# Will this change to a Trainium2 kernel pass its check?

The kernel runs 3 model parts in a row (persimmon, moonl, qwen317) on the 8 cores of one Trainium2 chip. It is written with Tile and Bass and kept as a source tree under src/, which a build step joins into one file. The check builds it, runs it in the instruction-level simulator with the race detector on, and compares the outputs with a reference. The source before the change passes.

## The change

~~~diff
--- a/src/common/tables.py
+++ b/src/common/tables.py
@@ -6,18 +6,20 @@
 OUT_OF_SIGHT = -1e30
 SEL = 80
 SWAP = 2 * P + 2 * SEL + 16
-def build(job):
-    nc, m = job.nc, job.mem
+def load(job):
     table = np.zeros((P, 3 * P + 2 * SEL + 16), np.float32)
     table[:, :P] = np.eye(P)
     table[:, P : 2 * P] = np.where(np.arange(P)[:, None] >= np.arange(P)[None, :], 0.0, OUT_OF_SIGHT)
     table[np.arange(P), 2 * P + SEL + np.arange(P) % 16] = 1.0
     table[np.arange(P), SWAP + (np.arange(P) ^ 32)] = 1.0
-    source = nc.inline_tensor(table, name="tables")
+    source = job.nc.inline_tensor(table, name="tables")
+    batch = Batch(job, job.act, "tables_landed")
+    batch.load(job.mem.table32[:], source[:, :])
+    job.table_landed = batch.landed()
+def cast(job):
+    m = job.mem
     job.touch(m.table32, m.table16)
-    batch = Batch(job, job.act, "tables_landed")
-    batch.load(m.table32[:], source[:, :])
-    hold(job.dve, batch.landed())
+    hold(job.dve, job.table_landed)
     job.tables_ready = job.V.tick(job.dve.tensor_copy(m.table16[:], m.table32[:]))
     job.ident = m.table16[:, :P]
     job.causal = m.table16[:, P : 2 * P]
--- a/src/persimmon/attention.py
+++ b/src/persimmon/attention.py
@@ -2,7 +2,7 @@
 from src.persimmon.config import HEAD, HEADS
 class View:
     prefix, heads, chunks, chunks_a_step = "p_", HEADS, 4, 1
-    fillers = {0: 3, 1: 2, 2: 2, 3: 2, 4: 2, 5: 1, 6: 1}
+    fillers = {0: 2, 1: 1, 4: 10, 5: 1, 6: 1}
     def __init__(self, job):
         self.job, self.mem = job, job.mem
         self.operands = [job.mem.qkT], [job.mem.v], [job.mem.wo]
--- a/src/persimmon/norm_in.py
+++ b/src/persimmon/norm_in.py
@@ -28,7 +28,7 @@
     hold(job.act, job.norm_cols_ready)
     block = lambda k: src[:].rearrange("p (c k) -> p k c", k=BLOCKS)[:, k, :]
     gain, bias = (lambda k: m.norm_cols[:, 0, k : k + 1]), (lambda k: m.norm_cols[:, 1, k : k + 1])
-    marks, _ = flip_rows(job, block, ROWS, BLOCKS, banks, out, gain, bias, (normed,))
+    marks, _ = flip_rows(job, block, ROWS, BLOCKS, banks, out, gain, bias, (normed, job.tables_ready))
     job.result([out], marks)
 def arrange(job, half):
     m, marks = job.mem, []
--- a/src/persimmon/opening.py
+++ b/src/persimmon/opening.py
@@ -15,9 +15,9 @@
                 plan.load_own_rows(job, half, j, batch)
         self.own = [[b.landed()] for b in batches]
         plan.load_inputs(job)
-        tables.build(job)
-        self.rows = Batch(job, job.act, "rows_landed")
-        plan.load_rows(job, self.rows)
+        tables.load(job)
+        self.rows, self.angles = Batch(job, job.act, "rows_landed"), Batch(job, job.act, "angles_landed")
+        plan.load_rows(job, self.rows, self.angles)
         job.act.preload_act_table_set("natural_log_exp_and_others")
         norms.constants(job)
         job.v_marks, job.qkT_marks = [None] * 6, [None] * 6
@@ -26,12 +26,13 @@
         job, m = self.job, self.mem
         normed = norm_in.norm_half(job, half, self.own[half])
         if not half:
+            tables.cast(job)
             norm_in.columns(job)
         job.pe_ready = job.tables_ready
         norm_in.flip_half(job, half, normed, m.banks[4:6] if half else m.banks[6:8])
     def spread(self, vectors):
         tables.vectors(self.job, vectors)
-        spread_rows(self.job, self.rows.landed(), self.mem.banks[2:4])
+        spread_rows(self.job, self.rows.landed(), self.angles.landed(), self.mem.banks[2:4])
         turn_tables(self.job)
     def arrange(self, half):
         marks = norm_in.arrange(self.job, half)
@@ -49,9 +50,11 @@
         self.rotation.finish(self.sets[t])
     def flip(self, t, bank):
         self.rotation.flip(t, self.sets[t], self.mem.banks[bank])
-    def projections(self, tiles):
+    def projections(self, tiles, vectors):
         for t in tiles:
             self.all(t)
+            if t == 0:
+                self.spread(vectors)
             if t == 1:
                 self.arrange(1)
             self.begin(t)
--- a/src/persimmon/plan.py
+++ b/src/persimmon/plan.py
@@ -74,7 +74,7 @@
             w = ins[f"persimmon_w_{n}"].rearrange("(p k) c -> p k c", k=16)
             ks = slice(8 * part, 8 * part + 8)
             job.wqkv_marks[part].append(load(m.wqkv[:, j, ks, :], w[:, ks, :]))
-def load_rows(job, batch):
+def load_rows(job, batch, angles):
     m, ins, at = job.mem, job.ins, 0
     job.touch(m.small_rows, m.angles)
     for n in ("b_q", "b_k", "b_v", "g_qn", "g_kn"):
@@ -82,7 +82,7 @@
         batch.load(m.small_rows[:, at : at + src.shape[1]], src)
         at += src.shape[1]
     for j, n in enumerate(("cos", "sin")):
-        batch.load(m.angles[:, j], ins[f"persimmon_{n}"].rearrange("(t p) c -> p t c", p=128))
+        angles.load(m.angles[:, j], ins[f"persimmon_{n}"].rearrange("(t p) c -> p t c", p=128))
 def load_weights(job, after):
     m, ins, load = job.mem, job.ins, job.stream.load
     job.touch(m.wo, m.wup, m.wdn)
--- a/src/persimmon/rotate.py
+++ b/src/persimmon/rotate.py
@@ -5,7 +5,7 @@
 Op, Act = mybir.AluOpType, mybir.ActivationFunctionType
 AX = mybir.AxisListType
 PARTS = ((slice(0, TURN), slice(TURN, 2 * TURN), -1.0), (slice(TURN, 2 * TURN), slice(0, TURN), 1.0))
-def spread_rows(job, landed, banks):
+def spread_rows(job, landed, angles_landed, banks):
     m, pe = job.mem, job.pe
     job.touch(m.ones, m.small_rows, m.qkv_bias, m.head_gain, *(b.pair for b in banks))
     job.ones_ready = job.V.tick(job.dve.memset(m.ones[:], 1.0))
@@ -18,11 +18,12 @@
     job.act.activation(m.qkv_bias[:, 512:], banks[1].f32[:, :256], Act.Copy)
     gains = m.head_gain[:].rearrange("p j e -> p (j e)")
     banks[1].free = job.A.tick(job.act.activation(gains, banks[1].f32[:, 256:384], Act.Copy))
-    job.spread_marks = [banks[0].free, banks[1].free, landed]
+    job.spread_marks = [banks[0].free, banks[1].free]
+    job.angles_landed = angles_landed
 def tables(job):
     m, pool, G = job.mem, job.pool, job.G
     job.touch(m.turn_a, m.turn_b, m.angles, m.head_gain)
-    hold(pool, *job.spread_marks)
+    hold(pool, *job.spread_marks, job.angles_landed)
     cos, sin = m.angles[:, 0], m.angles[:, 1]
     for j, scale in ((0, SCALE), (1, 1.0)):
         every = lambda cut: m.head_gain[:, j, cut].unsqueeze(1).broadcast_to([128, TILES, cut.stop - cut.start])
--- a/src/schedule.py
+++ b/src/schedule.py
@@ -34,9 +34,8 @@
             opening.norm(1)
         x.gather(m.first1[:], m.flipped1[:])
     with job.section():
-        opening.spread(p_plan.VECTORS + m_plan.VECTORS + q_plan.VECTORS)
         opening.arrange(0)
-        opening.projections(range(5))
+        opening.projections(range(5), p_plan.VECTORS + m_plan.VECTORS + q_plan.VECTORS)
         steps = p_attention.begin(job).tiles(range(6), sender(job))
         advance(steps, 2)
         opening.all(5)
~~~

## Review

The diff moves opening.spread from before opening.arrange(0) into projections, after self.all(t) for t equal to 0, and moves tables.cast into norm. In src/persimmon/opening.py, the file of those hunks, in what order do all, begin, finish, flip and arrange run?

~~~text
$ cat -n src/persimmon/opening.py | sed -n '1,75p'
1	from src.common import norms, tables
2	from src.common.stream import Batch
3	from src.persimmon import norm_in, plan
4	from src.persimmon.qkv import project
5	from src.persimmon.rotate import Rotation, spread_rows
6	from src.persimmon.rotate import tables as turn_tables
7	class Opening:
8	    def __init__(self, job):
9	        m = self.mem = job.mem
10	        self.job = job
11	        job.touch(m.rows0, m.rows1)
12	        batches = [Batch(job, engine, f"own_rows{half}") for half, engine in enumerate((job.sp, job.act))]
13	        for j in range(3):
14	            for half, batch in enumerate(batches):
15	                plan.load_own_rows(job, half, j, batch)
16	        self.own = [[b.landed()] for b in batches]
17	        plan.load_inputs(job)
18	        tables.build(job)
19	        self.rows = Batch(job, job.act, "rows_landed")
20	        plan.load_rows(job, self.rows)
21	        job.act.preload_act_table_set("natural_log_exp_and_others")
22	        norms.constants(job)
23	        job.v_marks, job.qkT_marks = [None] * 6, [None] * 6
24	        self.rotation, self.sets, self.full, self.flipped = Rotation(job), {}, {}, {}
25	    def norm(self, half):
26	        job, m = self.job, self.mem
27	        normed = norm_in.norm_half(job, half, self.own[half])
28	        if not half:
29	            norm_in.columns(job)
30	        job.pe_ready = job.tables_ready
31	        norm_in.flip_half(job, half, normed, m.banks[4:6] if half else m.banks[6:8])
32	    def spread(self, vectors):
33	        tables.vectors(self.job, vectors)
34	        spread_rows(self.job, self.rows.landed(), self.mem.banks[2:4])
35	        turn_tables(self.job)
36	    def arrange(self, half):
37	        marks = norm_in.arrange(self.job, half)
38	        if half:
39	            plan.load_weights(self.job, marks[-2:])
40	            plan.load_bias_rows(self.job)
41	        self.flipped.update(dict.fromkeys(range(3 * half, 3 * half + 3), marks))
42	    def banks(self, t):
43	        return (self.mem.banks[7], self.mem.banks[6]) if t == 5 else (self.mem.banks[t % 3], self.mem.banks[3 + t % 3])
44	    def all(self, t):
45	        self.full[t] = project(self.job, t, self.flipped[t], *self.banks(t))
46	    def begin(self, t):
47	        self.sets[t] = self.rotation.begin(t, self.full[t], *self.banks(t))
48	    def finish(self, t):
49	        self.rotation.finish(self.sets[t])
50	    def flip(self, t, bank):
51	        self.rotation.flip(t, self.sets[t], self.mem.banks[bank])
52	    def projections(self, tiles):
53	        for t in tiles:
54	            self.all(t)
55	            if t == 1:
56	                self.arrange(1)
57	            self.begin(t)
58	            if t:
59	                self.finish(t - 1)
60	            if t > 1:
61	                self.flip(t - 2, 6 + t % 2)
62	    def close(self, bank):
63	        tables.columns(self.job, self.mem.banks[bank])
64	        self.job.result([self.mem.hT], [self.sets[5].flipped])
~~~

opening.py line 43 gives tile 0 banks 0 and 3, and line 34 gives spread_rows banks 2 and 3; the order question is answered by lines 52 to 61, but what the callees use is not shown. Line 4 imports project from qkv. What does project leave in the second bank, and does it need bank.free or a spread result?

~~~text
$ cat -n src/persimmon/qkv.py | sed -n '1,50p'
1	from src.common.order import hold
2	from src.persimmon.config import BLOCKS, COLS
3	def project(job, t, flipped, qk_bank, v_bank):
4	    m, pe = job.mem, job.pe
5	    job.touch(m.hT, m.wqkv, qk_bank.pair, v_bank.pair)
6	    hold(pe, qk_bank.free, v_bank.free)
7	    for k in range(BLOCKS):
8	        hold(pe, flipped[k])
9	        if k % 8 == 0:
10	            hold(pe, *job.wqkv_marks[k // 8])
11	        rows, first, last = m.hT[:, k, 128 * t : 128 * t + 128], k == 0, k == BLOCKS - 1
12	        pe.matmul(qk_bank.f32, rows, m.wqkv[:, 0:2, k, :], start=first, stop=last)
13	        end = pe.matmul(v_bank.f32[:, :COLS], rows, m.wqkv[:, 2, k, :], start=first, stop=last)
14	    return job.P.tick(end)
~~~

Tile 0 and spread_rows meet in bank 3 (opening.py 43 and 34). Line 5 imports Rotation and spread_rows from rotate. Which parts of its two banks does spread_rows write, on what does it wait, and when does Rotation.begin read the banks of tile 0?

~~~text
$ cat -n src/persimmon/rotate.py | sed -n '1,75p'
1	from concourse import mybir
2	from src.common.norms import inverse_root
3	from src.common.order import Ring, hold
4	from src.persimmon.config import EPS, HEAD, SCALE, TILES, TURN
5	Op, Act = mybir.AluOpType, mybir.ActivationFunctionType
6	AX = mybir.AxisListType
7	PARTS = ((slice(0, TURN), slice(TURN, 2 * TURN), -1.0), (slice(TURN, 2 * TURN), slice(0, TURN), 1.0))
8	def spread_rows(job, landed, banks):
9	    m, pe = job.mem, job.pe
10	    job.touch(m.ones, m.small_rows, m.qkv_bias, m.head_gain, *(b.pair for b in banks))
11	    job.ones_ready = job.V.tick(job.dve.memset(m.ones[:], 1.0))
12	    hold(pe, job.ones_ready, landed)
13	    pe.matmul(banks[0].f32, m.ones[:1, :], m.small_rows[:, :512], start=True, stop=True)
14	    full = job.P.tick(pe.matmul(banks[1].f32[:, :384], m.ones[:1, :], m.small_rows[:, 512:], start=True, stop=True))
15	    hold(job.dve, full)
16	    banks[0].free = job.V.tick(job.dve.tensor_copy(m.qkv_bias[:, :512], banks[0].f32))
17	    hold(job.act, full)
18	    job.act.activation(m.qkv_bias[:, 512:], banks[1].f32[:, :256], Act.Copy)
19	    gains = m.head_gain[:].rearrange("p j e -> p (j e)")
20	    banks[1].free = job.A.tick(job.act.activation(gains, banks[1].f32[:, 256:384], Act.Copy))
21	    job.spread_marks = [banks[0].free, banks[1].free, landed]
22	def tables(job):
23	    m, pool, G = job.mem, job.pool, job.G
24	    job.touch(m.turn_a, m.turn_b, m.angles, m.head_gain)
25	    hold(pool, *job.spread_marks)
26	    cos, sin = m.angles[:, 0], m.angles[:, 1]
27	    for j, scale in ((0, SCALE), (1, 1.0)):
28	        every = lambda cut: m.head_gain[:, j, cut].unsqueeze(1).broadcast_to([128, TILES, cut.stop - cut.start])
29	        rest = slice(2 * TURN, HEAD)
30	        for to, other, sign in PARTS:
31	            pool.tensor_tensor(m.turn_a[:, :, j, to], cos, every(to), Op.mult)
32	            last = G.tick(pool.tensor_tensor(m.turn_b[:, :, j, to], sin, every(other), Op.mult))
33	            hold(pool, last)
34	            last = G.tick(pool.tensor_scalar(m.turn_b[:, :, j, to], m.turn_b[:, :, j, to], sign * scale, None, Op.mult))
35	        last = G.tick(pool.tensor_copy(m.turn_a[:, :, j, rest], every(rest)))
36	        if scale != 1.0:
37	            hold(pool, last)
38	            last = G.tick(pool.tensor_scalar(m.turn_a[:, :, j, :], m.turn_a[:, :, j, :], scale, None, Op.mult))
39	    job.turn_ready = last
40	class Scratch:
41	    def __init__(self, m, i):
42	        self.qk, self.turned, self.squares = (getattr(m, f"{n}{i}") for n in ("qk", "turned", "squares"))
43	        self.crossed, self.qkr, self.sums = (getattr(m, f"{n}{i}") for n in ("crossed", "qkr", "qk_sums"))
44	        self.squared = self.reduced = self.summed = self.flipped = self.ready = None
45	class Rotation:
46	    def __init__(self, job):
47	        self.job, self.sets = job, Ring([Scratch(job.mem, i) for i in range(2)])
48	    def begin(self, t, full, qk_bank, v_bank):
49	        job, m, s = self.job, self.job.mem, self.sets.next()
50	        dve, act, pool = job.dve, job.act, job.pool
51	        job.touch(m.qkv_bias, m.v, m.turn_a, m.turn_b, qk_bank.pair, v_bank.pair)
52	        job.touch(s.qk, s.turned, s.squares, s.crossed)
53	        hold(dve, full, s.squared, s.summed, *job.spread_marks)
54	        flat = s.qk[:].rearrange("p h e -> p (h e)")
55	        qk = qk_bank.free = job.V.tick(dve.tensor_tensor(flat, qk_bank.f32, m.qkv_bias[:, :512], Op.add))
56	        hold(act, qk, s.reduced)
57	        s.squared = job.A.tick(act.activation(s.squares[:], s.qk[:], Act.Square))
58	        v_bank.free = job.V.tick(dve.tensor_tensor(m.v[:, t, :], v_bank.f32[:, :256], m.qkv_bias[:, 512:], Op.add))
59	        job.v_marks[t] = v_bank.free
60	        four = lambda ap: ap.rearrange("p (j h) e -> p j h e", j=2)
61	        spread = lambda ap: ap.unsqueeze(2).broadcast_to([128, 2, 4, ap.shape[-1]])
62	        hold(pool, qk, job.turn_ready, s.ready)
63	        turned = job.G.tick(pool.tensor_tensor(four(s.turned[:]), four(s.qk[:]), spread(m.turn_a[:, t]), Op.mult))
64	        for to, other, _ in PARTS:
65	            crossed = four(s.crossed[:, :, to])
66	            last = job.G.tick(pool.tensor_tensor(crossed, four(s.qk[:, :, other]), spread(m.turn_b[:, t, :, to]), Op.mult))
67	        hold(pool, turned, last)
68	        both = s.turned[:, :, : 2 * TURN]
69	        s.summed = job.G.tick(pool.tensor_tensor(both, both, s.crossed[:], Op.add))
70	        return s
71	    def finish(self, s):
72	        job, dve = self.job, self.job.dve
73	        sums, scale = s.sums[:, :8], s.sums[:, 8:]
74	        job.touch(s.sums, s.qkr, s.squares, s.turned)
75	        hold(dve, s.squared)
~~~

project writes its second bank through COLS columns (qkv.py 13) and waits on free marks; spread_rows writes 384 columns of its second bank and waits on ones and landed; begin reads 256 columns of it (rotate.py 58). Where are banks, f32 and pair defined, and do banks 0 to 7 stand for separate memory?

~~~text
$ grep -rnE 'banks\b.*=|\.pair\b|\bf32\b.*=|class Bank|def touch|COLS\b.*=|table32|table16|def section|def result|\bfree = None' src
src/qwen317/project.py:8:    job.touch(m.h3T, m.wqkv3, m.qk3, m.v3, m.turned3, m.crossed3, m.junk3, m.qkr3, m.stats3, m.turn3, m.pick, bank.pair)
src/qwen317/enter.py:9:    job.touch(m.x3, m.h3, m.stats3, m.table16)
src/qwen317/enter.py:13:        job.touch(bank.pair)
src/qwen317/enter.py:16:        read = job.P.tick(pe.matmul(bank.f32[:n, :], chosen, stacked[:, cut], start=True, stop=True))
src/qwen317/enter.py:31:    job.touch(m.h3, m.h3T, m.table16, m.vec_cols, bank.pair)
src/qwen317/prepare.py:7:    job.touch(m.kcache, m.table16)
src/qwen317/prepare.py:10:        job.touch(bank.pair)
src/qwen317/attend.py:13:    job.touch(m.qkr3, m.spread_q, m.kcache, m.junk3, m.stats3, m.table16, bank.pair, flip_bank.pair)
src/qwen317/attend.py:25:        last = pe.matmul(bank.f32[:ROWS, :], m.spread_q[:, b, :], m.kcache[:, b, :], start=b == 0, stop=b == SEQUENCES - 1)
src/qwen317/attend.py:36:    bank.free = job.A.tick(act.activation(m.p3[:], bank.f32[:ROWS, :], Act.Exp, bias=s(8), accum_out=s(9)))
src/qwen317/attend.py:45:    job.touch(m.p3, m.spread_p, m.vcache, m.mix3, m.mixr3, m.mixT3, m.v3, m.stats3, m.table16, bank.pair, flip_bank.pair)
src/moonl/tail.py:4:def rows_out(job, half, banks, only=None):
src/moonl/mlp.py:9:        self.job, self.banks = job, m.ring(0, 1, 2, 3)
src/moonl/mlp.py:18:            slot, fulls, banks = self.silus.next(), [], [self.banks.next() for _ in range(2)]
src/moonl/mlp.py:20:                job.touch(bank.pair, slot.t)
src/moonl/mlp.py:24:                    last = pe.matmul(bank.f32[:, :width], w, tokens[:, :, k, :], start=k == 0, stop=k == BLOCKS - 1)
src/moonl/mlp.py:27:            banks[0].free = job.A.tick(act.activation(slot.t[:, :width], banks[0].f32[:, :width], Act.Silu))
src/moonl/mlp.py:33:            banks[1].free = slot.free = job.V.tick(dve.tensor_tensor(out, gate, up, Op.mult))
src/moonl/project.py:17:    job.touch(m.turn2_0, m.turn2_1, m.wide_angles, m.table16, bank.pair)
src/moonl/project.py:28:        self.job, self.banks, self.swap_banks = job, m.ring(0, 1, 2, 3), m.ring(4, 5)
src/moonl/project.py:34:        job.touch(bank.pair)
src/moonl/project.py:37:            last = pe.matmul(bank.f32[:, :width], weights(k), source(k), start=k == 0, stop=k == blocks - 1)
src/moonl/project.py:49:        job.touch(m.wq2, m.qnT, m.qrT, m.table16, m.turn2_0, m.turn2_1, m.qraw, m.qt, m.qx)
src/moonl/project.py:60:            bank.free = job.A.tick(act.activation(dst, by_core(bank.f32[:, :width]), Act.Copy, scale=SCALE))
src/moonl/project.py:63:        job.touch(swapped.pair)
src/moonl/project.py:65:        done = job.P.tick(pe.matmul(swapped.f32[:, :width], swap(job), raw, start=True, stop=True))
src/moonl/project.py:101:            job.touch(bank.pair)
src/moonl/project.py:104:                last = pe.matmul(bank.f32[:, :256], m.latp[:, k, t, :], values[:, k, :, PLAIN:], start=k == 0, stop=k == LATENT_BLOCKS - 1)
src/moonl/enter.py:28:    job.touch(own, m.wkv, lat, room, spin, m.own_angles, bank.pair)
src/moonl/enter.py:31:        last = pe.matmul(bank.f32[:n, :448], own[:, k, :], m.wkv[:, k, :], start=k == 0, stop=k == BLOCKS - 1)
src/moonl/enter.py:34:    squared = job.A.tick(act.activation(lat[:n, :LATENT], bank.f32[:n, :LATENT], Act.Square, accum_out=room[:n, 2:3]))
src/moonl/enter.py:51:    job.touch(lat, m.table16, m.vec_cols, flip_bank.pair)
src/schedule.py:99:        banks = m.ring(0, 1, 2, 3)
src/schedule.py:147:            projection.banks, projection.swap_banks = m.ring(0, 1, 7), m.ring(4)
src/schedule.py:201:    banks, q_banks, flip_bank = m.ring(0, 1, 2, 3), m.ring(0, 1, 2, 3), m.banks[4]
src/common/flip.py:4:def flip_rows(job, block, rows, blocks, banks, out, gain, bias=None, wait=()):
src/common/flip.py:6:    job.touch(job.mem.table16)
src/common/flip.py:10:        job.touch(bank.pair)
src/common/products.py:4:def partial_sums(job, banks, rows, blocks, weights, chunks, out, wait=(), tokens=128):
src/common/products.py:9:        job.touch(bank.pair)
(100 lines in all)
~~~

The lines printed do not define bank, f32 or pair, because the list stopped at 40 of 100. They show m.ring and m.banks as members of job.mem. Where are ring, pair, the bank class, touch and section defined, and where is COLS set?

~~~text
$ grep -rnE 'def ring|def touch|def section|def result|class .*(Bank|Mem|Batch|Ring|Job)|self\.(pair|f32|banks) =|\.f32 =|self\.f32|self\.pair|^(.*, )?COLS.* =|def (hold|landed|vectors|advance)|self\.banks\b' src
src/moonl/mlp.py:9:        self.job, self.banks = job, m.ring(0, 1, 2, 3)
src/moonl/mlp.py:18:            slot, fulls, banks = self.silus.next(), [], [self.banks.next() for _ in range(2)]
src/moonl/project.py:28:        self.job, self.banks, self.swap_banks = job, m.ring(0, 1, 2, 3), m.ring(4, 5)
src/moonl/project.py:33:        bank = self.banks.next()
src/moonl/project.py:100:            bank = self.banks.next()
src/common/arena.py:7:class Bank:
src/common/arena.py:9:        self.pair = pair
src/common/arena.py:10:        self.f32 = pair[:, 512 * half : 512 * half + 512]
src/common/arena.py:11:        self.b16 = self.f32.bitcast(BF16)
src/common/arena.py:17:        self.pairs = [nc.alloc_psum_tensor(f"pair{i}", [128, 1024], F32) for i in range(4)]
src/common/arena.py:18:        self.banks = [Bank(self.pairs[i // 2], i % 2) for i in range(8)]
src/common/arena.py:32:    def ring(self, *numbers):
src/common/arena.py:33:        return Ring(self.banks[i] for i in numbers)
src/common/stream.py:14:class Batch:
src/common/stream.py:20:    def landed(self):
src/common/tables.py:29:def vectors(job, names):
src/common/order.py:12:def hold(engine, *marks):
src/common/order.py:16:class Ring:
src/common/job.py:6:class Job:
src/common/job.py:19:    def section(self):
src/common/job.py:27:    def touch(self, *tensors):
src/common/job.py:32:    def result(self, tensors, marks):
src/common/attend.py:13:def advance(steps, n):
src/persimmon/config.py:3:COLS = HEADS * HEAD
src/persimmon/opening.py:45:        self.full[t] = project(self.job, t, self.flipped[t], *self.banks(t))
src/persimmon/opening.py:47:        self.sets[t] = self.rotation.begin(t, self.full[t], *self.banks(t))
src/persimmon/mlp.py:9:        self.job, self.banks = job, m.ring(0, 1, 2, 3)
src/persimmon/mlp.py:17:            bank, slot = self.banks.next(), self.relus.next()
~~~

By arena.py lines 7 to 18 and 33, f32 is half of a pair, and eight banks come from four pairs, so bank 3 is the second half of pair1 and is the same memory for project and spread_rows. Does the arena let placed tensors share bytes?

~~~text
$ cat -n src/common/arena.py | sed -n '1,60p'
1	from concourse import mybir
2	from src.common.order import Ring
3	F32, BF16 = mybir.dt.float32, mybir.dt.bfloat16
4	SIZE = {F32: 4, BF16: 2}
5	BASE = 16512
6	BYTES = 212736
7	class Bank:
8	    def __init__(self, pair, half):
9	        self.pair = pair
10	        self.f32 = pair[:, 512 * half : 512 * half + 512]
11	        self.b16 = self.f32.bitcast(BF16)
12	        self.free = None
13	class Arena:
14	    def __init__(self, nc):
15	        self.nc, self.placed, self.mem = nc, [], {}
16	        self.slab = nc.alloc_sbuf_tensor("slab", [128, BYTES], mybir.dt.uint8)
17	        self.pairs = [nc.alloc_psum_tensor(f"pair{i}", [128, 1024], F32) for i in range(4)]
18	        self.banks = [Bank(self.pairs[i // 2], i % 2) for i in range(8)]
19	    def place(self, name, shape, dtype, at, phases):
20	        size = SIZE[dtype]
21	        for n in shape[1:]:
22	            size *= n
23	        assert at % 32 == 0 and at + size <= BYTES, (name, at, size)
24	        for other, lo, hi, first, last in self.placed:
25	            apart = at >= hi or lo >= at + size or phases[0] > last or first > phases[1]
26	            assert apart, f"{name} at {at}+{size} meets {other} at {lo}..{hi}"
27	        self.placed.append((name, at, at + size, *phases))
28	        self.mem[name] = self.nc.alloc_sbuf_tensor_at(name, list(shape), dtype, offset=BASE + at)
29	        return self.mem[name]
30	    def __getattr__(self, name):
31	        return self.__dict__["mem"][name]
32	    def ring(self, *numbers):
33	        return Ring(self.banks[i] for i in numbers)
~~~

The list of definitions gives job.py lines 6, 19, 27 and 32: Job, section, touch and result. The diff moves touch of table32 after its load, and spread between project and begin. What do touch and section do?

~~~text
$ cat -n src/common/job.py | sed -n '1,60p'
1	from contextlib import contextmanager
2	from src.common.arena import Arena
3	from src.common.exchange import Exchange
4	from src.common.order import Clock, hold
5	from src.common.stream import Stream
6	class Job:
7	    def __init__(self, tc, ins, outs):
8	        self.tc, self.nc, self.ins, self.outs = tc, tc.nc, ins, outs
9	        nc = tc.nc
10	        self.pe, self.dve, self.act, self.pool, self.sp = nc.tensor, nc.vector, nc.scalar, nc.gpsimd, nc.sync
11	        self.P, self.V, self.A, self.G = (Clock(tc, f"{n}_count") for n in ("pe", "dve", "act", "pool"))
12	        self.mem = Arena(nc)
13	        self.early, self.late = tc.alloc_semaphore("section_open"), tc.alloc_semaphore("section_result")
14	        self.stream = Stream(self, depth=12)
15	        self.exchange = Exchange(self)
16	        self.rank, self.rank_on_act = self.sp.partition_id(), self.act.partition_id()
17	        self.done, self.results = None, []
18	    @contextmanager
19	    def section(self):
20	        self.done, self.results = {(self.early, 1): [], (self.late, 1): []}, []
21	        with self.tc.tile_critical(done=self.done):
22	            self.pe.nop().then_inc(self.early, 1)
23	            yield
24	            hold(self.pool, *self.results)
25	            self.pool.nop().then_inc(self.late, 1)
26	        self.done = None
27	    def touch(self, *tensors):
28	        listed = self.done[self.early, 1]
29	        for t in tensors:
30	            if all(t.name != x.name for x in listed):
31	                listed.append(t[:])
32	    def result(self, tensors, marks):
33	        self.done[self.late, 1] += [t[:] for t in tensors]
34	        self.results += marks
~~~

stream.py line 14 is the Batch class, and the diff creates a fresh Batch named angles_landed and stores a landed mark before use. How does Batch count its loads, which semaphore does it take, and does landed taken early give the same count as landed taken late?

~~~text
$ cat -n src/common/stream.py | sed -n '1,60p'
1	from src.common.order import Mark, hold
2	class Stream:
3	    def __init__(self, job, depth):
4	        self.job, self.depth, self.count = job, depth, 0
5	        self.sems = [job.tc.alloc_semaphore(f"load{i}") for i in range(depth)]
6	    def load(self, dst, src, after=()):
7	        sp, lap, sem = self.job.sp, self.count // self.depth, self.sems[self.count % self.depth]
8	        if lap:
9	            sp.wait_ge(sem, 16 * lap)
10	        hold(sp, *after)
11	        sp.dma_start(dst, src).then_inc(sem, 16)
12	        self.count += 1
13	        return Mark(sem, 16 * lap + 16)
14	class Batch:
15	    def __init__(self, job, engine, name):
16	        self.engine, self.sem, self.count = engine, job.tc.alloc_semaphore(name), 0
17	    def load(self, dst, src):
18	        self.engine.dma_start(dst, src).then_inc(self.sem, 16)
19	        self.count += 1
20	    def landed(self):
21	        return Mark(self.sem, 16 * self.count)
~~~

table32 placement is not in arena.py, which asserts disjoint bytes per phase in place; touch only lists tensors of the open section; Batch owns one semaphore, and landed counts sixteen per load issued so far. The diff has a hunk in src/schedule.py. Do Opening and norm(0) share one section, and what precedes and follows projections?

~~~text
$ cat -n src/schedule.py | sed -n '1,66p'
1	from src.common.attend import advance, finish
2	from src.moonl import attention as m_attention
3	from src.moonl import config as m_config
4	from src.moonl import enter as m_enter
5	from src.moonl import middle as m_middle
6	from src.moonl import mlp as m_mlp
7	from src.moonl import plan as m_plan
8	from src.moonl import project as m_project
9	from src.moonl import tail as m_tail
10	from src.persimmon import attention as p_attention
11	from src.persimmon import middle as p_middle
12	from src.persimmon import mlp as p_mlp
13	from src.persimmon import opening as p_opening
14	from src.persimmon import plan as p_plan
15	from src.persimmon import tail as p_tail
16	from src.qwen317 import attend as q_attend
17	from src.qwen317 import enter as q_enter
18	from src.qwen317 import finish as q_finish
19	from src.qwen317 import plan as q_plan
20	from src.qwen317 import prepare as q_prepare
21	from src.qwen317 import project as q_project
22	def numbered(m, name, numbers):
23	    return [getattr(m, f"{name}{i}") for i in numbers]
24	def sender(job):
25	    return lambda tile: getattr(job.mem, f"send{tile % 3}")
26	def persimmon_opening(job):
27	    m, x = job.mem, job.exchange
28	    with x.block([m.first0[:], m.first1[:]], sends=2):
29	        with job.section():
30	            opening = p_opening.Opening(job)
31	            opening.norm(0)
32	        x.gather(m.first0[:], m.flipped0[:])
33	        with job.section():
34	            opening.norm(1)
35	        x.gather(m.first1[:], m.flipped1[:])
36	    with job.section():
37	        opening.spread(p_plan.VECTORS + m_plan.VECTORS + q_plan.VECTORS)
38	        opening.arrange(0)
39	        opening.projections(range(5))
40	        steps = p_attention.begin(job).tiles(range(6), sender(job))
41	        advance(steps, 2)
42	        opening.all(5)
43	        m_plan.load_projections(job, [opening.full[5]])
44	        opening.begin(5)
45	        advance(steps, 1)
46	        opening.finish(4)
47	        opening.flip(3, 7)
48	        advance(steps, 2)
49	        opening.flip(4, 7)
50	        advance(steps, 1)
51	        opening.finish(5)
52	        advance(steps, 2)
53	        opening.flip(5, 7)
54	        opening.close(7)
55	    return opening.own, steps
56	def persimmon_attention_up(job, own, steps):
57	    m, x = job.mem, job.exchange
58	    received = numbered(m, "recv", range(6))
59	    if True:
60	        for t in range(6):
61	            if t == 4:
62	                with job.section():
63	                    advance(steps, 1)
64	                    normed = p_middle.norm_rows(job, 0, own[0], m.ring(0, 1, 7))
65	                    p_middle.flip_half(job, 0, normed, (m.banks[0], m.banks[1]))
66	                x.gather(m.gathered0[:], m.flipped0[:])
~~~

The diff adds job.tables_ready to the wait of flip_rows in norm_in.py, and moves the table cast behind norm_half(0), so a read of table16 or of tables_ready before the cast is open. Does norm_half or columns use the table, and what waits does the half-0 flip now have?

~~~text
$ cat -n src/persimmon/norm_in.py | sed -n '1,55p'
1	from concourse import mybir
2	from src.common.flip import flip_rows
3	from src.common.norms import layer_stats
4	from src.common.order import hold
5	from src.persimmon.config import BLOCKS, EPS
6	Op, Act = mybir.AluOpType, mybir.ActivationFunctionType
7	ROWS = 48
8	ON_ACT = (2, 5, 8, 11, 14)
9	def columns(job):
10	    m = job.mem
11	    job.touch(m.norm_cols16, m.norm_cols)
12	    hold(job.dve, *job.norm_cols_marks)
13	    job.norm_cols_ready = job.V.tick(job.dve.tensor_copy(m.norm_cols[:], m.norm_cols16[:]))
14	def norm_half(job, half, arrived):
15	    m, dve = job.mem, job.dve
16	    x, out = getattr(m, f"rows{half}"), getattr(m, f"normed{half}")
17	    job.touch(x, out, m.room)
18	    hold(dve, *arrived)
19	    parts = [x[:, 512 * i : 512 * i + 512] for i in range(4)]
20	    mean, scale, ready = layer_stats(job, parts, EPS, m.room[:ROWS, :])
21	    hold(dve, ready)
22	    return job.V.tick(dve.tensor_scalar(out[:], x[:], mean, scale, Op.subtract, Op.mult))
23	def flip_half(job, half, normed, banks):
24	    m = job.mem
25	    src, out = getattr(m, f"normed{half}"), getattr(m, f"flipped{half}")
26	    job.touch(src, m.norm_cols)
27	    hold(job.dve, job.norm_cols_ready)
28	    hold(job.act, job.norm_cols_ready)
29	    block = lambda k: src[:].rearrange("p (c k) -> p k c", k=BLOCKS)[:, k, :]
30	    gain, bias = (lambda k: m.norm_cols[:, 0, k : k + 1]), (lambda k: m.norm_cols[:, 1, k : k + 1])
31	    marks, _ = flip_rows(job, block, ROWS, BLOCKS, banks, out, gain, bias, (normed,))
32	    job.result([out], marks)
33	def arrange(job, half):
34	    m, marks = job.mem, []
35	    src = getattr(m, f"first{half}")
36	    job.touch(m.hT)
37	    for k in range(BLOCKS):
38	        dst = m.hT[:, k, 384 * half : 384 * half + 384].rearrange("p (t r i) -> p r t i", t=3, r=8)
39	        part = src[:, :, k, :].rearrange("p r (t i) -> p r t i", i=16)
40	        if k in ON_ACT:
41	            marks.append(job.A.tick(job.act.activation(dst, part, Act.Copy)))
42	        else:
43	            marks.append(job.V.tick(job.dve.tensor_copy(dst, part)))
44	    job.result([src], [marks[-1], marks[-2]])
45	    return marks
~~~

The diff changes the keys of fillers in attention.py from 0 to 6 (seven keys) to 0, 1, 4, 5 and 6, so a bank or order that the filler steps depend on is open. How does View hand out these counts, and which memory do the filler steps use beside attention?

~~~text
$ cat -n src/common/attend.py | sed -n '1,75p'
1	from concourse import mybir
2	from src.common.arena import BF16, F32
3	from src.common.order import Ring, Slot, hold
4	from src.common.warm import keep
5	Op, Act = mybir.AluOpType, mybir.ActivationFunctionType
6	AX = mybir.AxisListType
7	def place(mem, prefix, at, phases):
8	    for i in range(2):
9	        mem.place(f"{prefix}probs{i}", (128, 768), BF16, at + 1536 * i, phases)
10	        mem.place(f"{prefix}probsT{i}", (128, 768), BF16, at + 3072 + 1536 * i, phases)
11	        mem.place(f"{prefix}mixT{i}", (128, 256), BF16, at + 6144 + 512 * i, phases)
12	    mem.place(f"{prefix}soft_room", (128, 8), F32, at + 7168, phases)
13	def advance(steps, n):
14	    for _ in range(n):
15	        assert next(steps) is None
16	def finish(steps):
17	    while (done := next(steps)) is None:
18	        pass
19	    return done
20	class Unit:
21	    def __init__(self, tile, head):
22	        self.tile, self.head, self.keys = tile, head, 128 * (tile + 1)
23	class Attention:
24	    def __init__(self, job, view):
25	        m = job.mem
26	        self.job, self.view = job, view
27	        self.score_banks = Ring([m.banks[0:2], m.banks[2:4]])
28	        self.flip_banks, self.mix_bank = m.ring(4, 5), m.banks[6]
29	        self.out_banks, self.late_banks = m.ring(7), m.ring(7, 0, 1, 2, 3)
30	        pair = lambda name: Ring([Slot(getattr(m, f"{view.prefix}{name}{i}")) for i in range(2)])
31	        self.probs, self.flips, self.mixes = pair("probs"), pair("probsT"), pair("mixT")
32	        self.room = getattr(m, f"{view.prefix}soft_room")
33	        self.rooms = Ring([self.room[:, 2 * i : 2 * i + 2] for i in range(4)])
34	        self.chunks, self.copies = [], []
35	    def tiles(self, tiles, send):
36	        units = [Unit(t, h) for t in tiles for h in range(self.view.heads)]
37	        n = len(units)
38	        for i in range(-2, n + 1):
39	            keep(self.job, self.out_banks.items[0], self.view.fillers.get(i, 0))
40	            if i + 2 < n:
41	                self.scores(units[i + 2])
42	            if 0 <= i + 1 < n:
43	                self.soften(units[i + 1])
44	            if 0 <= i < n:
45	                self.flip(units[i])
46	            if i >= 1:
47	                self.mix(units[i - 1])
48	            done = [self.output(self.out_banks) for _ in range(min(self.view.chunks_a_step, len(self.chunks)))]
49	            if i >= 1 and units[i - 1].head == self.view.heads - 1:
50	                self.collect(units[i - 1], send(units[i - 1].tile))
51	            yield done[-1] if done else None
52	        while self.chunks:
53	            yield self.output(self.late_banks)
54	    def scores(self, u):
55	        job, pe = self.job, self.job.pe
56	        u.banks = self.score_banks.next()
57	        u.pair = u.banks[0].pair
58	        job.touch(u.pair, job.mem.table16, *self.view.operands[0])
59	        hold(pe, u.banks[0].free, u.banks[1].free, *self.view.score_marks(u.tile))
60	        for start in range(0, u.keys, 512):
61	            stop = min(start + 512, u.keys)
62	            terms = self.view.score_terms(u.head, u.tile, slice(start, stop))
63	            for j, (q, k) in enumerate(terms):
64	                ends = stop < u.keys and j == len(terms) - 1
65	                pe.matmul(u.pair[:, start:stop], q, k, start=j == 0, stop=ends)
66	        u.scored = job.P.tick(pe.matmul(u.pair[:, u.keys - 128 : u.keys], job.ident, job.causal, start=False, stop=True))
67	    def soften(self, u):
68	        job = self.job
69	        u.probs, room = self.probs.next(), self.rooms.next()
70	        top, u.total = room[:, 0:1], room[:, 1:2]
71	        job.touch(u.pair, self.room, u.probs.t)
72	        u.p, s = u.probs.t[:, : u.keys], u.pair[:, : u.keys]
73	        hold(job.dve, u.scored)
74	        maxed = job.V.tick(job.dve.tensor_reduce(top, s, AX.X, Op.max, negate=True))
75	        hold(job.act, maxed, u.probs.free)
~~~

schedule.py 29 to 31 answer that Opening and norm(0) share a section; norm_half and columns name no table16; attend.py 39 sends the filler counts to keep with bank 7. Open from these lines: does keep hold bank 7, does flip_rows honour its wait argument, and which engine work do vectors add before spread_rows?

~~~text
$ grep -rnE 'def keep|def vectors|def flip_rows|hold\(.*(bank|wait|landed|marks|ready)|vec|for _ in range|bank\.free =|tables_ready|warm|matmul\(bank|pe\.transpose' src/common
src/common/flip.py:4:def flip_rows(job, block, rows, blocks, banks, out, gain, bias=None, wait=()):
src/common/flip.py:7:    hold(pe, *wait)
src/common/flip.py:11:        hold(pe, bank.free)
src/common/flip.py:13:            last = pe.transpose(bank.b16[:, rows * at : rows * at + rows], block(k), job.ident[:rows, :rows])
src/common/flip.py:24:        bank.free = (job.V if which else job.A).tick(last)
src/common/products.py:6:    hold(pe, *wait)
src/common/products.py:10:        hold(pe, bank.free)
src/common/products.py:12:            last = pe.matmul(bank.f32[:tokens, :], rows(k), weights(k, cut), start=k == 0, stop=k == blocks - 1)
src/common/products.py:16:            bank.free = job.V.tick(job.dve.tensor_copy(out[:, cut], bank.f32[:tokens, :]))
src/common/products.py:19:            bank.free = job.A.tick(job.act.activation(out[:, cut], bank.f32[:tokens, :], Act.Copy))
src/common/warm.py:2:def keep(job, bank, n):
src/common/warm.py:5:        hold(job.pe, job.tables_ready, bank.free)
src/common/warm.py:6:        for _ in range(n):
src/common/warm.py:7:            job.pe.matmul(bank.f32, job.ident, job.mem.table16[:, :512], start=True, stop=True)
src/common/tables.py:20:    hold(job.dve, batch.landed())
src/common/tables.py:21:    job.tables_ready = job.V.tick(job.dve.tensor_copy(m.table16[:], m.table32[:]))
src/common/tables.py:29:def vectors(job, names):
src/common/tables.py:31:    job.touch(m.vec_rows)
src/common/tables.py:32:    batch = Batch(job, job.act, "vectors_landed")
src/common/tables.py:36:        batch.load(m.vec_rows[at : at + n, :], src.rearrange("(n p) -> n p", p=P))
src/common/tables.py:38:    job.vec_first, job.vec_count, job.vec_landed = first, at, batch.landed()
src/common/tables.py:40:    m, n = job.mem, job.vec_count
src/common/tables.py:41:    job.touch(m.vec_rows, m.vec_cols, bank.pair)
src/common/tables.py:42:    hold(job.pe, job.tables_ready, job.vec_landed, bank.free)
src/common/tables.py:43:    flipped = job.P.tick(job.pe.transpose(bank.b16[:, :n], m.vec_rows[:n, :], job.ident[:n, :n]))
src/common/tables.py:45:    bank.free = job.cols_ready = job.V.tick(job.dve.tensor_copy(m.vec_cols[:, :n], bank.b16[:, :n]))
src/common/tables.py:47:    at = job.vec_first[name] + k
src/common/tables.py:48:    return job.mem.vec_cols[:, at : at + 1]
src/common/order.py:12:def hold(engine, *marks):
src/common/fold.py:11:        hold(pe, bank.free)
src/common/fold.py:13:            pe.matmul(bank.f32[:rows, :], bias[0][:, :rows], bias[1][:, cut], start=True, stop=False)
src/common/fold.py:16:            last = pe.matmul(bank.f32[:rows, :], adder(job, j, rows), tile[:, cut], start=first, stop=ends)
src/common/fold.py:19:        bank.free = job.V.tick(dve.tensor_tensor(out[part, cut], bank.f32[part, :], base[part, cut], Op.add))
src/common/job.py:10:        self.pe, self.dve, self.act, self.pool, self.sp = nc.tensor, nc.vector, nc.scalar, nc.gpsimd, nc.sync
src/common/attend.py:4:from src.common.warm import keep
src/common/attend.py:14:    for _ in range(n):
src/common/attend.py:48:            done = [self.output(self.out_banks) for _ in range(min(self.view.chunks_a_step, len(self.chunks)))]
src/common/attend.py:59:        hold(pe, u.banks[0].free, u.banks[1].free, *self.view.score_marks(u.tile))
src/common/attend.py:86:        hold(pe, ready, u.bank.free)
src/common/attend.py:89:            last = pe.transpose(u.bank.b16[:, cut], u.p[:, cut], job.ident)
(49 lines in all)
~~~

keep holds bank 7's free mark (warm.py 5), flip_rows holds its wait on PE (flip.py 7), and vectors loads through a Batch on ACT (tables.py 32 to 36). Bank 3 is decided: spread_rows overwrites columns 0 to 383 after project and before begin reads 0 to 255. Does the check report wrong values?

## Verdict

1. The change moves spread from before arrange(0) to between all(0) and begin(0), splits off the angles load, moves the table cast behind norm_half(0) and changes the fillers.
2. Bank 3 fires. opening.py 43 gives tile 0 banks 0 and 3; qkv.py 13 leaves the v product in bank 3. opening.py 34 gives spread_rows banks 2 and 3, and arena.py 10 and 18 make bank 3 one memory. Before, spread ran first, and project held the free mark of rotate.py 20. Now rotate.py 14 writes columns 0 to 383 of bank 3 with start=True and no wait for the v reader. begin (rotate.py 58) then adds qkv_bias to columns 0 to 255, which hold the spread bias, so v of tile 0 becomes twice the bias.
3. Race closed for bank 3: both writers are on PE, ACT holds full (rotate.py 17), and begin holds spread_marks (rotate.py 53). The overwrite is ordered.
4. Cycle: PE waits for ones from DVE and landed (rotate.py 12); begin follows. No cycle appears in these lines.
5. Cast: flip_rows holds tables_ready on PE (flip.py 7); norm_half and columns name no table16. Touch only lists tensors (job.py 27 to 31).
6. Counts: each Batch has its own semaphore (stream.py 16); pool now holds the angles mark.
7. Fillers: keep holds bank 7 free (warm.py 5). The placement of table32 was not read and stays open, with little weight.
8. The risk that weighs most is bank 3: wrong values.

Forecast: wrong values.

## The check

~~~text
tile_stack_persimmon_moonl_qwen317.py: 39 modules, 1836 lines
Relative error of output 0 in the simulator: 2.760e-01
Relative error of output 1 in the simulator: 4.195e-01
Relative error of output 2 in the simulator: 1.863e-01
E   AssertionError: relative error 2.760038e-01 > 2e-2 in output 0
E   assert 0.27600375872123867 < 0.02
1 failed
~~~

## Finding the cause

The check reported wrong values in all three outputs, which agrees with the lost v product of tile 0 in bank 3. Tile 0 leaves banks 1 and 2 unused by opening.py line 43. What runs before persimmon_opening, and which lines name banks 1 or 2 by number?

~~~text
$ grep -rnE 'persimmon_opening|q_prepare\.|q_enter\.|banks\[|m\.ring\(|^def ' src/schedule.py
22:def numbered(m, name, numbers):
24:def sender(job):
26:def persimmon_opening(job):
55:def persimmon_attention_up(job, own, steps):
63:                    normed = p_middle.norm_rows(job, 0, own[0], m.ring(0, 1, 7))
64:                    p_middle.flip_half(job, 0, normed, (m.banks[0], m.banks[1]))
74:            normed = p_middle.norm_rows(job, 1, own[1], m.ring(6, 7))
76:            p_middle.flip_half(job, 1, normed, (m.banks[4], m.banks[5]))
85:def own_rows(job, half):
87:def enter_moonl(job, half):
89:    job.tail_marks[half] = p_tail.rows_out(job, m_config.HALVES[half], m.ring(6, 7))[-1:]
91:def persimmon_down_moonl_entry(job):
96:    flips = (m.banks[4], m.banks[5])
98:        banks = m.ring(0, 1, 2, 3)
116:            ready = m_enter.latent(job, 0, own, flipped, m.banks[6])
118:            lat = m_enter.flip_latent(job, 0, ready, m.banks[7])
130:            m_project.turn_tables(job, m.banks[4], [lowered])
131:            ready = m_enter.latent(job, 1, own, flipped, m.banks[6])
135:            lat = m_enter.flip_latent(job, 1, ready, m.banks[7])
143:            p_tail.rows_out(job, (5,), m.ring(0, 1, 7))
146:            projection.banks, projection.swap_banks = m.ring(0, 1, 7), m.ring(4)
154:def moonl_attention(job, attention, steps, projected):
166:                    normed = m_middle.norm_rows(job, 0, m.ring(0, 1))
169:            own, _ = m_enter.flip(job, 0, m.middle_normed, normed, "moonl_g_m", (m.banks[4], m.banks[5]))
173:            q_prepare.flip_keys(job, range(8), m.ring(2, 3))
174:            normed = m_middle.norm_rows(job, 1, m.ring(0, 1))
175:            q_prepare.flip_keys(job, range(8, 16), m.ring(2, 3))
176:            q_prepare.clear(job, [attention.read])
179:            own, _ = m_enter.flip(job, 1, m.middle_normed, normed, "moonl_g_m", (m.banks[4], m.banks[5]))
194:                    q_prepare.tables(job)
196:def moonl_down_qwen317(job, gate_up):
200:    banks, q_banks, flip_bank = m.ring(0, 1, 2, 3), m.ring(0, 1, 2, 3), m.banks[4]
210:        m_tail.rows_out(job, 1, m.ring(6, 7), only=4)
214:        normed = q_enter.pick(job, m.recv5, q_banks)
217:        m_tail.rows_out(job, 1, m.ring(6, 7))
220:        q_enter.flip(job, normed, flip_bank)
221:        q_project.project(job, m.banks[5])
222:        m_tail.rows_out(job, 0, m.ring(6, 7))
225:        scored = q_attend.scores(job, m.banks[6], flip_bank)
226:        softened = q_attend.soften(job, m.banks[6], scored)
(43 lines in all)
~~~

spread_rows has no wait on the free marks of its two banks (rotate.py 12), so banks with no earlier reader and no unread product are looked for. Which lines in src/persimmon pass or pick banks, and does any of them touch bank 1 or bank 2 before spread?

~~~text
$ grep -rnE 'banks\[|banks\b.*\(|\.ring\(|spread_marks|angles_landed|tables\.(load|cast)' src/persimmon
src/persimmon/norm_in.py:31:    marks, _ = flip_rows(job, block, ROWS, BLOCKS, banks, out, gain, bias, (normed, job.tables_ready))
src/persimmon/opening.py:18:        tables.load(job)
src/persimmon/opening.py:19:        self.rows, self.angles = Batch(job, job.act, "rows_landed"), Batch(job, job.act, "angles_landed")
src/persimmon/opening.py:29:            tables.cast(job)
src/persimmon/opening.py:32:        norm_in.flip_half(job, half, normed, m.banks[4:6] if half else m.banks[6:8])
src/persimmon/opening.py:35:        spread_rows(self.job, self.rows.landed(), self.angles.landed(), self.mem.banks[2:4])
src/persimmon/opening.py:43:    def banks(self, t):
src/persimmon/opening.py:44:        return (self.mem.banks[7], self.mem.banks[6]) if t == 5 else (self.mem.banks[t % 3], self.mem.banks[3 + t % 3])
src/persimmon/opening.py:46:        self.full[t] = project(self.job, t, self.flipped[t], *self.banks(t))
src/persimmon/opening.py:48:        self.sets[t] = self.rotation.begin(t, self.full[t], *self.banks(t))
src/persimmon/opening.py:52:        self.rotation.flip(t, self.sets[t], self.mem.banks[bank])
src/persimmon/opening.py:66:        tables.columns(self.job, self.mem.banks[bank])
src/persimmon/mlp.py:9:        self.job, self.banks = job, m.ring(0, 1, 2, 3)
src/persimmon/mlp.py:17:            bank, slot = self.banks.next(), self.relus.next()
src/persimmon/mlp.py:36:def down(job, tile, out, banks, wait, chunks=range(WIDTH // 512)):
src/persimmon/middle.py:31:    marks, _ = flip_rows(job, block, ROWS, BLOCKS, banks, out, gain, bias, (normed,))
src/persimmon/rotate.py:8:def spread_rows(job, landed, angles_landed, banks):
src/persimmon/rotate.py:13:    pe.matmul(banks[0].f32, m.ones[:1, :], m.small_rows[:, :512], start=True, stop=True)
src/persimmon/rotate.py:14:    full = job.P.tick(pe.matmul(banks[1].f32[:, :384], m.ones[:1, :], m.small_rows[:, 512:], start=True, stop=True))
src/persimmon/rotate.py:16:    banks[0].free = job.V.tick(job.dve.tensor_copy(m.qkv_bias[:, :512], banks[0].f32))
src/persimmon/rotate.py:18:    job.act.activation(m.qkv_bias[:, 512:], banks[1].f32[:, :256], Act.Copy)
src/persimmon/rotate.py:20:    banks[1].free = job.A.tick(job.act.activation(gains, banks[1].f32[:, 256:384], Act.Copy))
src/persimmon/rotate.py:21:    job.spread_marks = [banks[0].free, banks[1].free]
src/persimmon/rotate.py:22:    job.angles_landed = angles_landed
src/persimmon/rotate.py:26:    hold(pool, *job.spread_marks, job.angles_landed)
src/persimmon/rotate.py:54:        hold(dve, full, s.squared, s.summed, *job.spread_marks)
~~~

The lines list tile 0 with banks 0 and 3, spread with banks 2 and 3, and half flips with banks 4 to 7; schedule.py's list was cut at 40 of 43 and showed no call ahead of persimmon_opening. The patch gives spread banks 1 and 2. Do all three outputs now stay within the limit?

The message names relative errors of 2.760e-01, 4.195e-01 and 1.863e-01. The hunk in projections sets opening.spread between all(0) and begin(0). project(0) writes the v product to bank 3 (qkv.py 13; banks(0) gives banks 0 and 3). spread_rows then takes banks[2:4] and rotate.py 14 writes columns 0 to 383 of bank 3 with start=True, while the v product is unread. begin(0) waits on spread_marks and reads columns 0 to 255, so it adds the bias to the bias and v of tile 0 loses its product. Before the change, spread ran first, and project waited on the free mark of bank 3. Banks 1 and 2 hold no product then; project(1) and project(2) wait on their free marks (qkv.py 6).

~~~diff
--- a/src/persimmon/opening.py
+++ b/src/persimmon/opening.py
@@ -32,7 +32,7 @@
         norm_in.flip_half(job, half, normed, m.banks[4:6] if half else m.banks[6:8])
     def spread(self, vectors):
         tables.vectors(self.job, vectors)
-        spread_rows(self.job, self.rows.landed(), self.angles.landed(), self.mem.banks[2:4])
+        spread_rows(self.job, self.rows.landed(), self.angles.landed(), self.mem.banks[1:3])
         turn_tables(self.job)
     def arrange(self, half):
         marks = norm_in.arrange(self.job, half)
~~~

The check likely passes, with all three outputs under 2e-2: v of tile 0 keeps its product, and the two spread products lie in banks 1 and 2, whose free marks project(1) and project(2) wait on. No new race or cycle is expected.

~~~text
tile_stack_persimmon_moonl_qwen317.py: 39 modules, 1836 lines
Relative error of output 0 in the simulator: 3.856e-03
Relative error of output 1 in the simulator: 5.331e-03
Relative error of output 2 in the simulator: 5.075e-03
1 passed
~~~

## Why

The change calls spread in src/persimmon/opening.py between all(0) and begin(0). By then project(0) has put tile 0's v product into bank 3 (qkv.py 13). spread_rows, given banks[2:4], writes columns 0 to 383 of bank 3 (rotate.py 14) before begin(0) has read columns 0 to 255. begin(0) waits on spread_marks, so it adds the v bias to that same bias and the product is lost. Changing banks[2:4] to banks[1:3], and nothing else, brought the three errors from 2.760e-01, 4.195e-01 and 1.863e-01 to below 6e-3, and the check passed.

In these runs spread failed where it wrote bank 3 between tile 0's v product and its read; it held in banks 2 and 3 before project(0), and in banks 1 and 2 between project(0) and begin(0).

Read before the verdict: src/persimmon/opening.py:1-75, src/persimmon/qkv.py:1-50, src/persimmon/rotate.py:1-75, src/common/arena.py:1-60, src/common/job.py:1-60, src/common/stream.py:1-60, src/schedule.py:1-66, src/persimmon/norm_in.py:1-55, src/common/attend.py:1-75.
